# Will this change to a Trainium2 kernel pass its check?

The kernel runs 4 model parts in a row (aimv2, gmlpb, mamba370, rnnt) on the 8 cores of one Trainium2 chip. It is written with Tile and Bass and kept as a source tree under src/, which a build step joins into one file. The check builds it, runs it in the instruction-level simulator with the race detector on, and compares the outputs with a reference. The source before the change passes.

## The change

~~~diff
--- a/src/aimv2/attention.py
+++ b/src/aimv2/attention.py
@@ -43,8 +43,8 @@
         self.env.nc.tensor.transpose(out=self.back, in_=self.o[:], identity=self.env.consts.ident[:])
     def emit(self):
         self.env.nc.scalar.copy(out=self.out, in_=self.back.rearrange("p (c n) -> p c n", c=self.out.shape[1]))
-def pipelined(env, qkv, mix, tiles):
-    blocks = [Block(env, qkv, mix, i, 3 * (n % 2), (6, 7)) for n, i in enumerate(tiles)]
+def pipelined(env, qkv, jobs):
+    blocks = [Block(env, qkv, mix, i, 3 * (n % 2), (6, 7)) for n, (mix, i) in enumerate(jobs)]
     for b in blocks[:2]:
         b.scores()
         b.top_of_row()
@@ -64,8 +64,10 @@
         if n:
             blocks[n - 1].emit()
         b.divide()
+        yield n
     b.turn_back(b.ps[1])
     b.emit()
+    yield n + 1
 def in_background(env, qkv, mix, tiles):
     for i in tiles:
         b = Block(env, qkv, mix, i, 4, (7, 7))
--- a/src/aimv2/mlp.py
+++ b/src/aimv2/mlp.py
@@ -1,6 +1,6 @@
 from src.aimv2.config import DK, GROUP, HT, LOADS
 from src.common.env import ACT, ALU
-from src.common.tables import EXP_TANH, use
+from src.common.tables import EXP_TANH, LOG_EXP, use
 N = 96
 def silu_times(env, out, tmp, gate, up):
     nc = env.nc
@@ -35,7 +35,9 @@
                     w, m = self.w[m0 + i]
                     for k in range(DK):
                         nc.tensor.matmul(ps[:, j, i, :], w[:, j, k, 128 * m : 128 * m + 128], h2[:, k, :], start=k == 0, stop=k == DK - 1)
+            env.background("c", 1)
             silu_times(env, self.hid[:, m0 : m0 + GROUP, :], env.tile("act_ab")[:], ps[:, 0], ps[:, 1])
+        use(env, LOG_EXP)
         for _ in self.project(0, 3):
             pass
         return self.y0T
--- a/src/aimv2/mlp_tp.py
+++ b/src/aimv2/mlp_tp.py
@@ -30,7 +30,7 @@
                         yield
             silu_times(env, hid[:n, m, :], env.tile("act_c")[:n], *(p[:n].rearrange("p r c -> p (r c)") for p in ps))
             yield
-        banks, part = env.banks([5, 6]), env.tile("part_c")
+        banks, part = env.banks([4, 5]), env.tile("part_c")
         for d in range(DK):
             ps = banks.tile([128, CORES, C])
             for m, (_, n) in enumerate(TP_TILES):
--- a/src/aimv2/norm_in.py
+++ b/src/aimv2/norm_in.py
@@ -39,24 +39,23 @@
         for j, ps in enumerate(self.ps):
             at = 128 * (2 * pair + j)
             self.env.nc.vector.tensor_copy(out=self.qkv.hT[:, :, at : at + 128], in_=ps[:])
-    def run(self):
+    def run(self, before_last):
         env, qkv, pairs = self.env, self.qkv, TILES // 2
         use(env, LOG_EXP)
-        warm(env, 14)
+        warm(env, 11)
         for n in range(pairs):
             self.squares(n)
-            qkv.store()
             if n:
                 self.store(n - 1)
             self.scale(n)
             self.turn()
-            if n == 1:
+            if n == 0:
                 qkv.fold()
-            if n < 2:
-                warm(env, 5)
+            if n < 3:
+                warm(env, (6, 11, 4)[n])
             qkv.after_pair(n - 1)
+        before_last()
         self.store(pairs - 1)
-        qkv.store()
         qkv.after_pair(pairs - 1)
         qkv.store()
 def own_x(env, part):
--- a/src/aimv2/oproj.py
+++ b/src/aimv2/oproj.py
@@ -1,22 +1,26 @@
 from src.aimv2.config import D, DK, HEADS, PARTS
-from src.common.env import ALU
-from src.common.norms import rms_scale
+from src.common.env import ACT, ALU
+from src.common.norms import rsqrt
 def oproj(env, part, w_o, got, xT, vec, banks, rms_bank):
     nc, n = env.nc, PARTS[part][0]
     x2, xg, sq, rs, h2 = (env.tile(f"{k}_{part}") for k in ("x2", "xg", "sq", "rs", "h2"))
-    first = None
-    for bank, d0 in zip(banks, (0, DK // 2)):
-        ps = env.bank(bank, [128, DK // 2, n])
-        for d in range(DK // 2):
-            at = 128 * (d0 + d)
+    total, half, first = env.bank(rms_bank, [128, n]), DK // 2, None
+    for j in range(2):
+        ps, cut = env.bank(banks[j], [128, half, n]), slice(half * j, half * j + half)
+        for d in range(half):
+            at = 128 * (half * j + d)
             for k in range(HEADS):
                 nc.tensor.matmul(ps[:, d, :], w_o[:, k, at : at + 128], got[:, k, :], start=k == 0, stop=k == HEADS - 1)
-        cut = slice(d0, d0 + DK // 2)
         ins = nc.vector.tensor_tensor(out=x2[:, cut], in0=ps[:], in1=xT[:, cut], op=ALU.add)
         first = first or ins
+        nc.scalar.activation(out=sq[:, cut], in_=x2[:, cut], func=ACT.Square)
+        for d in range(half * j, half * j + half):
+            nc.vector.tensor_scalar(out=xg[:, d, :], in0=x2[:, d, :], scalar1=vec.col("g_m", d), scalar2=None, op0=ALU.mult)
     for d in range(DK):
-        nc.vector.tensor_scalar(out=xg[:, d, :], in0=x2[:, d, :], scalar1=vec.col("g_m", d), scalar2=None, op0=ALU.mult)
-    rms_scale(env, env.bank(rms_bank, [128, n])[:], sq[:], rs[:], x2[:], DK, D)
-    nc.vector.tensor_tensor(out=h2[:], in0=xg[:], in1=rs[:].unsqueeze(1).to_broadcast([128, DK, n]), op=ALU.mult)
+        nc.tensor.matmul(total[:], env.consts.ones[:], sq[:, d, :], start=d == 0, stop=d == DK - 1)
+    rsqrt(env, rs[:], total[:], 1.0 / D)
+    for j in range(2):
+        cut = slice(half * j, half * j + half)
+        nc.vector.tensor_tensor(out=h2[:, cut], in0=xg[:, cut], in1=rs[:].unsqueeze(1).to_broadcast([128, half, n]), op=ALU.mult)
     return x2, h2, first
 
--- a/src/aimv2/plan.py
+++ b/src/aimv2/plan.py
@@ -9,37 +9,37 @@
         "g_a16": Buf([128, DK], BF16, "start", "a_norm"),
         "g_a": Buf([128, DK], F32, "start", "a_norm"),
         "x_rs": Buf([128, 2], F32, "start", "a_norm", 4),
-        "hT": Buf([128, DK, T], BF16, "a_norm", "a_oproj"),
-        "w_qkv": Buf([128, 3, DK, E], BF16, "start", "a_oproj"),
-        "qT": Buf([128, T], BF16, "a_qkv", "m_in"),
-        "kT": Buf([128, T], BF16, "a_qkv", "m_in"),
-        "v": Buf([128, TILES, E], BF16, "a_qkv", "m_in"),
-        "att_p": Buf([128, T], BF16, "a_att", "m_in", 2),
-        "att_pt": Buf([128, TILES, 128], BF16, "a_att", "m_in", 2),
-        "att_s": Buf([128, 4], F32, "a_att", "m_in", 4),
-        "att_o": Buf([128, E], BF16, "a_att", "m_in", 2),
-        "w_o": Buf([128, HEADS, 1024], BF16, "a_norm", "m_in"),
+        "hT": Buf([128, DK, T], BF16, "a_norm", "a_att"),
+        "w_qkv": Buf([128, 3, DK, E], BF16, "start", "a_att"),
+        "qT": Buf([128, T], BF16, "a_qkv", "g_in"),
+        "kT": Buf([128, T], BF16, "a_qkv", "g_in"),
+        "v": Buf([128, TILES, E], BF16, "a_qkv", "g_in"),
+        "att_p": Buf([128, T], BF16, "a_att", "g_in", 2),
+        "att_pt": Buf([128, TILES, 128], BF16, "a_att", "g_in", 2),
+        "att_s": Buf([128, 4], F32, "a_att", "g_in", 4),
+        "att_o": Buf([128, E], BF16, "a_att", "g_in", 2),
+        "w_o": Buf([128, HEADS, 1024], BF16, "a_norm", "g_spat"),
         "w_dn0": Buf([128, HT, 512], BF16, "a_qkv", "a_mlp"),
         "w_dn1": Buf([128, HT, 512], BF16, "m_out", "end"),
         "hid_ab": Buf([128, HT, 96], BF16, "a_mlp", "end"),
         "act_ab": Buf([128, 2, 96], F32, "a_mlp", "a_mlp", 3),
-        "w_guC": Buf([128, 2, DK, 352], BF16, "m_mix", "r_mlp"),
-        "w_dnC": Buf([128, 3, 1024], BF16, "m_mix", "end"),
-        "h2_c_all": Buf([128, DK, 512], BF16, "m_mix", "r_mlp"),
-        "act_c": Buf([128, 512], F32, "r_rec", "end", 2),
-        "hid_c": Buf([128, 3, 512], BF16, "r_in", "end"),
+        "w_guC": Buf([128, 2, DK, 352], BF16, "g_out", "r_mlp"),
+        "w_dnC": Buf([128, 3, 1024], BF16, "g_out", "end"),
+        "h2_c_all": Buf([128, DK, 512], BF16, "g_out", "r_mlp"),
+        "act_c": Buf([128, 512], F32, "m_in", "end", 2),
+        "hid_c": Buf([128, 3, 512], BF16, "m_in", "end"),
         "part_c": Buf([128, 8, DK, 64], BF16, "r_mlp", "end"),
         "sums_c": Buf([128, 8, DK, 64], BF16, "r_mlp", "end"),
     }
     for i, (_, n) in enumerate(LOADS):
         b[f"w_gu{i}"] = Buf([128, 2, DK, 128 * n], BF16, "a_norm", "a_mlp")
-    for part, att, o, up, end in (("ab", "a_att", "a_oproj", "a_mlp", "end"), ("c", "a_oproj", "m_in", "m_mix", "end")):
+    for part, att, o, up, end in (("ab", "a_att", "a_oproj", "a_mlp", "end"), ("c", "a_att", "g_in", "m_in", "end")):
         n = PARTS[part][0]
         b |= {
             f"x_own_{part}": Buf([n, 1024], BF16, "a_norm", "a_att"),
-            f"xT_{part}": Buf([128, DK, n], BF16, "a_att", up),
+            f"xT_{part}": Buf([128, DK, n], BF16, "a_norm" if part == "ab" else "a_att", up),
             f"mix_{part}": Buf([128, HEADS, n], BF16, att, up),
-            f"got_{part}": Buf([128, HEADS, n], BF16, o, up),
+            f"got_{part}": Buf([128, HEADS, n], BF16, "start" if part == "ab" else o, up),
             f"x2_{part}": Buf([128, DK, n], F32, o, end),
             f"xg_{part}": Buf([128, DK, n], BF16, o, up),
             f"sq_{part}": Buf([128, DK, n], BF16, o, up),
@@ -49,5 +49,5 @@
         }
         for half in range(2):
             b[f"y0_{part}{half}"] = Buf([n, 512], BF16, "g_in" if part == "ab" else "r_in", "end")
-    return b | vectors.bufs("aimv2", 8, "start", "a_att", "m_in")
+    return b | vectors.bufs("aimv2", 8, "start", "a_att", "g_in")
 
--- a/src/aimv2/qkv.py
+++ b/src/aimv2/qkv.py
@@ -12,9 +12,9 @@
         self.gain16, self.gain = self.env.tile("g_a16"), self.env.tile("g_a")
         self.env.stream.load(self.gain16[:], self.env.ins["aimv2_g_a"].rearrange("(p k) -> p k", k=DK))
     def fold(self):
-        self.env.nc.vector.tensor_copy(out=self.gain[:], in_=self.gain16[:])
+        self.env.nc.gpsimd.tensor_copy(out=self.gain[:], in_=self.gain16[:])
         for k in range(DK):
-            self.env.nc.vector.tensor_scalar(out=self.w[:, :, k, :], in0=self.w[:, :, k, :], scalar1=self.gain[:, k : k + 1], scalar2=None, op0=ALU.mult)
+            self.env.nc.gpsimd.tensor_scalar(out=self.w[:, :, k, :], in0=self.w[:, :, k, :], scalar1=self.gain[:, k : k + 1], scalar2=None, op0=ALU.mult)
     def project(self, j, t0, n):
         nc, ps, dst = self.env.nc, self.banks.tile([128, 512]), (self.qT, self.kT)[j]
         for k in range(DK):
@@ -43,9 +43,8 @@
         self.banks = self.env.banks([6, 7])
         for tiles in (range(4), range(4, 8), range(8, 10)):
             self.value(tiles)
-        self.project(0, 512, 256)
+        self.project(0, 512, 512)
         self.store()
-    def query_c(self):
-        self.project(0, 768, 512)
+        self.project(0, 1024, 256)
         self.store()
 
--- a/src/aimv2/stages.py
+++ b/src/aimv2/stages.py
@@ -21,28 +21,27 @@
         for key, tiles in (("k", (2, 3)), ("q", (4, 5)), ("v", (6, 7, 8, 9))):
             qkv.load(key)
             norm.load(tiles)
-        self.vec.load()
         env.load_pid()
         own = {"ab": own_x(env, "ab")}
+        self.vec.load()
         self.mlp.load_up(0, 1)
-        self.w_o, self.mix = env.tile("w_o"), env.tile("mix_ab")
+        self.w_o, self.got, self.mix = env.tile("w_o"), env.tile("got_ab"), {p: env.tile(f"mix_{p}") for p in PARTS}
         env.stream.load(self.w_o[:], env.ins["aimv2_w_o"].rearrange("(k p) d -> p k d", p=128))
         own["c"] = own_x(env, "c")
-        self.mlp.load_up(1, 3)
-        norm.run()
-        pipelined(env, qkv, self.mix, PARTS["ab"][1])
-        self.vec.turn(7)
-        self.xT = {"ab": own_xT(env, "ab", own["ab"], 6), "c": own_xT(env, "c", own["c"], 7)}
+        self.mlp.load_up(1, 5)
+        self.xT = {}
+        norm.run(lambda: self.xT.update(ab=own_xT(env, "ab", own["ab"], 6)))
+        for n in pipelined(env, qkv, [(self.mix["ab"], i) for i in range(6)] + [(self.mix["c"], i) for i in (6, 7)]):
+            if n == 6:
+                exchange(env, [(self.got[:], self.mix["ab"][:])], rearrange="R p S k -> S p R k")
+        self.xT["c"] = own_xT(env, "c", own["c"], 3)
+        self.vec.turn(4)
     def cross(self):
-        env, got = self.env, self.env.tile("got_ab")
-        exchange(env, [(got[:], self.mix[:])], rearrange="R p S k -> S p R k")
-        self.qkv.query_c()
-        mix_c = env.tile("mix_c")
-        env.background.add("c", in_background(env, self.qkv, mix_c, PARTS["c"][1]))
-        env.background.add("c", self.rest_of_c(mix_c))
-        env.background("c", 3)
-        self.x2, self.h2, first = oproj(env, "ab", self.w_o, got, self.xT["ab"], self.vec, [0, 1], 2)
+        env = self.env
+        self.x2, self.h2, first = oproj(env, "ab", self.w_o, self.got, self.xT["ab"], self.vec, [0, 1], 2)
         env.stream.hold(first)
+        env.background.add("c", in_background(env, self.qkv, self.mix["c"], (8, 9)))
+        env.background.add("c", self.rest_of_c())
     def feed_forward(self):
         env = self.env
         env.y0T = self.mlp.run(self.h2, self.x2)
@@ -56,9 +55,9 @@
         yield from self.mlp.project(1, 7)
         send(env, "ab", rows(env, "ab", env.y0T, 1, 7), 1, "bg")
         yield
-    def rest_of_c(self, mix):
+    def rest_of_c(self):
         env, got = self.env, self.env.tile("got_c")
-        exchange(env, [(got[:], mix[:])], "bg", rearrange="R p S k -> S p R k")
+        exchange(env, [(got[:], self.mix["c"][:])], "bg", rearrange="R p S k -> S p R k")
         yield
         x2, h2, _ = oproj(env, "c", self.w_o, got, self.xT["c"], self.vec, [4, 5], 6)
         yield
--- a/src/mamba370/conv.py
+++ b/src/mamba370/conv.py
@@ -2,7 +2,7 @@
 from src.common.tables import SILU, use
 from src.mamba370.config import T, TAPS
 def conv(env, prm, u, c):
-    nc, ps = env.nc, env.bank(4 + c % 2, [128, T])
+    nc, ps = env.nc, env.bank(6 + c % 2, [128, T])
     use(env, SILU)
     for j in range(TAPS):
         nc.tensor.matmul(ps[:], prm.diag[:, c, j, :], u[:, c, j : j + T], start=j == 0, stop=j == TAPS - 1)
--- a/src/mamba370/plan.py
+++ b/src/mamba370/plan.py
@@ -13,7 +13,7 @@
         "m_heads": Buf([128, 3, MYH], F32, "g_in", "m_mix"),
         "m_small": Buf([128, 3, MYH], BF16, "g_in", "m_in"),
         "m_skip": Buf([128, 2, 128], BF16, "g_in", "m_mix"),
-        "m_w_o": Buf([128, INNER // 128, OUT], BF16, "g_in", "r_rec"),
+        "m_w_o": Buf([128, INNER // 128, OUT], BF16, "g_spat", "r_rec"),
         "m_junk": Buf([64, 512], BF16, "m_in", "m_in"),
         "m_rs": Buf([64, 1], F32, "m_in", "m_in"),
         "m_h_rows": Buf([64, 512], BF16, "m_in", "m_in"),
--- a/src/rnnt/plan.py
+++ b/src/rnnt/plan.py
@@ -3,15 +3,15 @@
 from src.rnnt.config import D, DK, HID, HT, SEQS, STEPS, T
 def bufs():
     b = vectors.bufs("rnnt", 32, "g_in", "r_in", "end")
-    for key, k, n, born, dies in (("w_in", DK, 1536, "g_in", "r_in"), ("w_back", DK, 1536, "g_in", "r_rec"), ("w_o", DK, D, "m_out", "end"), ("w_mup", DK, HID, "m_out", "end"), ("w_mdown", HT, D, "m_out", "end")):
+    for key, k, n, born, dies in (("w_in", DK, 1536, "g_out", "r_in"), ("w_back", DK, 1536, "g_out", "r_rec"), ("w_o", DK, D, "m_out", "end"), ("w_mup", DK, HID, "m_out", "end"), ("w_mdown", HT, D, "m_out", "end")):
         b[f"r_{key}"] = Buf([128, k, n], BF16, born, dies)
     for key in ("state", "r", "z", "n", "d"):
         b[f"r_{key}"] = Buf([128, DK, SEQS], F32, "r_rec", "r_rec", 2)
     for gate in "rz":
         b[f"r_drive_{gate}"] = Buf([128, 2, STEPS, DK, SEQS], BF16, "r_in", "r_rec")
     return b | {
-        "r_h0": Buf([SEQS, D], BF16, "g_in", "r_in"),
-        "r_b_in": Buf([1, 1536], BF16, "g_in", "r_in"),
+        "r_h0": Buf([SEQS, D], BF16, "g_out", "r_in"),
+        "r_b_in": Buf([1, 1536], BF16, "g_out", "r_in"),
         "r_h0T": Buf([128, DK, SEQS], BF16, "r_in", "r_rec"),
         "r_trail": Buf([128, DK, STEPS, SEQS], BF16, "r_rec", "end"),
         "r_x": Buf([128, DK, T], F32, "r_mlp", "end"),
--- a/src/schedule.py
+++ b/src/schedule.py
@@ -5,6 +5,7 @@
 from src.common.background import Background
 from src.common.env import Env
 from src.common.stream import Stream
+from src.common.warm import warm
 from src.gmlpb import plan as gmlpb_plan
 from src.gmlpb.stages import Gmlpb
 from src.mamba370 import plan as mamba_plan
@@ -24,36 +25,37 @@
             aimv2, gmlpb, mamba, rnnt = Aimv2(env), Gmlpb(env), Mamba(env), Rnnt(env)
             aimv2.attend()
             aimv2.cross()
-            aimv2.mlp.load_up(3, 6)
+            aimv2.mlp.load_up(5, 6)
             gmlpb.prm.load()
             gmlpb.prm.load_pos()
             aimv2.mlp.load_down(0)
             aimv2.feed_forward()
             mamba.prm.load()
             gmlpb.prm.load_out()
-            rnnt.prm.load()
             gmlpb.enter(aimv2.first_rows)
-            bg("c", 5)
+            bg("c", 1)
+            warm(env, 10, 0)
             gmlpb.project()
             bg.add("m", mamba.prm.prepare())
-            bg("c", 5)
             bg("m", 4)
+            bg("c", 1)
             gmlpb.spatial()
-            mamba.prm.load_out(0, 6)
+            mamba.prm.load_out(0, 8)
             bg.finish("m")
-            bg("c", 5)
             gmlpb.finish()
+            rnnt.prm.load()
             mamba.enter()
-            bg("c", 4)
+            bg("c", 1)
+            warm(env, 10, 0)
             mamba.scan()
-            mamba.prm.load_out(6, 16)
+            mamba.prm.load_out(8, 16)
             for _ in mamba.prm.prepare_out():
                 pass
-            bg("c", 1)
+            bg("c", 12)
             mamba.finish()
             rnnt.prm.fetch("w_o", "w_mup", "w_mdown")
             aimv2.mlp.load_down(1)
-            bg("c", 1)
+            bg("c", 3)
             bg.add("y2", mamba.rest())
             rnnt.recur()
             rnnt.finish()
~~~

## Review

The diff moves the lifetimes of many Buf entries in three plan files, such as w_o, got_ab and act_c, and it shifts the c background steps between stages. Where are the stage names such as g_in, g_spat and m_in ordered, and which file turns a Buf lifetime into an address?

~~~text
$ grep -rnE 'g_spat|Buf\b.*:|class |\.place|def (bank|banks|tile|background|finish|hold)\b' src
src/aimv2/stages.py:11:class Aimv2:
src/aimv2/norm_in.py:10:class NormIn:
src/aimv2/mlp.py:10:class Mlp:
src/aimv2/mlp_tp.py:7:class MlpTp:
src/aimv2/attention.py:10:class Block:
src/aimv2/qkv.py:3:class Qkv:
src/aimv2/qkv.py:42:    def finish(self):
src/schedule.py:15:STAGES = "start a_norm a_qkv a_att a_oproj a_mlp g_in g_spat g_out m_in m_mix m_out r_in r_rec r_mlp end".split()
src/common/arena.py:7:class Buf:
src/common/arena.py:31:class Arena:
src/common/arena.py:35:    def tile(self, name, shape=None):
src/common/arena.py:40:    def bank(self, i, shape, dtype=F32):
src/common/arena.py:43:class Banks:
src/common/arena.py:46:    def tile(self, shape, dtype=F32):
src/common/stream.py:3:class Stream:
src/common/stream.py:11:    def hold(self, after):
src/common/consts.py:13:class Consts:
src/common/vectors.py:3:    return {f"{name}_rows": Buf([128, 128], BF16, "start", turned), f"{name}_cols": Buf([128, n], F32, born, dies)}
src/common/vectors.py:8:class Vectors:
src/common/env.py:5:class Env:
src/common/env.py:21:    def banks(self, banks):
src/common/background.py:1:class Background:
src/common/background.py:14:    def finish(self, name):
src/gmlpb/params.py:6:class Params:
src/gmlpb/stages.py:9:class Gmlpb:
src/gmlpb/stages.py:34:    def finish(self):
src/gmlpb/plan.py:8:        "g_w_in": Buf([128, DK, 2, MY], BF16, "g_in", "g_spat"),
src/gmlpb/plan.py:11:        "g_b_u": Buf([P, 2], F32, "g_in", "g_spat"),
src/gmlpb/plan.py:12:        "g_b_side": Buf([1, MY], BF16, "g_in", "g_spat"),
src/gmlpb/plan.py:13:        "g_gain": Buf([128, 2, MY], BF16, "a_oproj", "g_spat"),
src/gmlpb/plan.py:14:        "g_b_pos": Buf([1, T], BF16, "a_oproj", "g_spat"),
src/gmlpb/plan.py:16:        "g_w_posT": Buf([128, TILES, T], BF16, "g_in", "g_spat"),
src/gmlpb/plan.py:23:        "g_h_all": Buf([128, 8, DK, N], BF16, "g_in", "g_spat"),
src/gmlpb/plan.py:25:        "g_side": Buf([128, TILES, MY], BF16, "g_in", "g_spat"),
src/gmlpb/plan.py:27:        "g_st_all": Buf([128, 8, TILES * 6], F32, "g_in", "g_spat"),
src/gmlpb/plan.py:28:        "g_u": Buf([P, 2, 8, N], BF16, "g_in", "g_spat"),
src/gmlpb/plan.py:29:        "g_mv": Buf([128, TILES, 2], F32, "g_spat", "g_spat"),
src/gmlpb/plan.py:30:        "g_rs": Buf([128, TILES], F32, "g_spat", "g_spat"),
src/gmlpb/plan.py:31:        "g_nrm": Buf([128, TILES, MY], BF16, "g_spat", "g_spat"),
src/gmlpb/plan.py:32:        "g_prod": Buf([P, 2, 8, N], BF16, "g_spat", "g_out"),
(55 lines in all)
~~~

The grep showed the stage order at src/schedule.py:15 and class Arena at src/common/arena.py:31, beside Banks at line 43. How does arena.py place a Buf, and does it check overlap by lifetime?

~~~text
$ cat -n src/common/arena.py | sed -n '1,60p'
1	from dataclasses import dataclass
2	from math import prod
3	from concourse import mybir
4	BF16, F32 = mybir.dt.bfloat16, mybir.dt.float32
5	LIMIT, BANK = 206 * 1024, 2048
6	@dataclass
7	class Buf:
8	    shape: list
9	    dtype: object
10	    born: str
11	    dies: str
12	    slots: int = 1
13	    @property
14	    def bytes(self):
15	        size = prod(self.shape[1:]) * (2 if self.dtype == BF16 else 4)
16	        return (size + 31) // 32 * 32 * self.slots
17	def place(bufs, stages):
18	    at, done = {}, []
19	    for name, b in sorted(bufs.items(), key=lambda kv: (-kv[1].bytes, kv[0])):
20	        lo, hi = stages.index(b.born), stages.index(b.dies)
21	        assert lo <= hi, name
22	        off = 0
23	        for o, size, l, h in sorted(done):
24	            if l <= hi and lo <= h and o < off + b.bytes and off < o + size:
25	                off = o + size
26	        at[name] = off
27	        done.append((off, b.bytes, lo, hi))
28	    top = max(o + s for o, s, _, _ in done)
29	    assert top <= LIMIT, f"SBUF plan needs {top} of {LIMIT} bytes"
30	    return at
31	class Arena:
32	    def __init__(self, env, stages, bufs):
33	        self.bufs, self.at, self.count = bufs, place(bufs, stages), {}
34	        self.sbuf, self.psum = env.pool("arena"), env.psum_pool("banks")
35	    def tile(self, name, shape=None):
36	        b, n = self.bufs[name], self.count.get(name, 0)
37	        self.count[name] = n + 1
38	        off = self.at[name] + b.bytes // b.slots * (n % b.slots)
39	        return self.sbuf.tile(list(shape or b.shape), b.dtype, offset=off, name=f"{name}_{n}")
40	    def bank(self, i, shape, dtype=F32):
41	        n = self.count[i] = self.count.get(i, 0) + 1
42	        return self.psum.tile(list(shape), dtype, offset=BANK * i, name=f"bank{i}_{n}")
43	class Banks:
44	    def __init__(self, arena, banks):
45	        self.arena, self.banks, self.n = arena, list(banks), 0
46	    def tile(self, shape, dtype=F32):
47	        self.n += 1
48	        return self.arena.bank(self.banks[(self.n - 1) % len(self.banks)], shape, dtype)
~~~

The lines showed that place() asserts the byte limit and avoids overlap by declared stage, and that tile() and bank() put a fresh tile at a fixed offset, with no check that the stage is current. Hazards to weigh include: (a) the byte limit; (b) a tile used past its dies stage or before its born stage; (c) a bank held across a background step; (d) queue order. Where do stages begin in src/schedule.py?

~~~text
$ cat -n src/schedule.py | sed -n '12,66p'
12	from src.rnnt import plan as rnnt_plan
13	from src.rnnt.stages import Rnnt
14	E = mybir.EngineType
15	STAGES = "start a_norm a_qkv a_att a_oproj a_mlp g_in g_spat g_out m_in m_mix m_out r_in r_rec r_mlp end".split()
16	def run(tc, ins, outs):
17	    bufs = consts.BUFS | aimv2_plan.bufs() | gmlpb_plan.bufs() | mamba_plan.bufs() | rnnt_plan.bufs()
18	    with Env(tc, ins, outs, STAGES, bufs) as env:
19	        env.stream, env.background = Stream(env), Background()
20	        bg = env.background
21	        with tc.manual_schedule(engines={E.PE, E.Activation, E.DVE, E.SP}):
22	            vectors.clear_rows(env, ("aimv2", "gmlpb", "mamba", "rnnt"))
23	            env.consts = consts.Consts(env)
24	            aimv2, gmlpb, mamba, rnnt = Aimv2(env), Gmlpb(env), Mamba(env), Rnnt(env)
25	            aimv2.attend()
26	            aimv2.cross()
27	            aimv2.mlp.load_up(3, 6)
28	            gmlpb.prm.load()
29	            gmlpb.prm.load_pos()
30	            aimv2.mlp.load_down(0)
31	            aimv2.feed_forward()
32	            mamba.prm.load()
33	            gmlpb.prm.load_out()
34	            rnnt.prm.load()
35	            gmlpb.enter(aimv2.first_rows)
36	            bg("c", 5)
37	            gmlpb.project()
38	            bg.add("m", mamba.prm.prepare())
39	            bg("c", 5)
40	            bg("m", 4)
41	            gmlpb.spatial()
42	            mamba.prm.load_out(0, 6)
43	            bg.finish("m")
44	            bg("c", 5)
45	            gmlpb.finish()
46	            mamba.enter()
47	            bg("c", 4)
48	            mamba.scan()
49	            mamba.prm.load_out(6, 16)
50	            for _ in mamba.prm.prepare_out():
51	                pass
52	            bg("c", 1)
53	            mamba.finish()
54	            rnnt.prm.fetch("w_o", "w_mup", "w_mdown")
55	            aimv2.mlp.load_down(1)
56	            bg("c", 1)
57	            bg.add("y2", mamba.rest())
58	            rnnt.recur()
59	            rnnt.finish()
60	            gmlpb.emit()
61	            for name in ("rest", "c"):
62	                bg.finish(name)
~~~

The hunk for src/aimv2/stages.py moves the exchange of got_ab and both registrations of background c. What does rest_of_c hold across yields, and where does the old code place the collectives?

~~~text
$ cat -n src/aimv2/stages.py | sed -n '11,84p'
11	class Aimv2:
12	    def __init__(self, env):
13	        self.env, ins = env, env.ins
14	        self.vec = Vectors(env, "aimv2", [("g_m", ins["aimv2_g_m"], 128)])
15	        self.qkv, self.mlp = Qkv(env), Mlp(env)
16	    def attend(self):
17	        env, qkv = self.env, self.qkv
18	        norm = NormIn(env, qkv)
19	        norm.load([0, 1])
20	        qkv.load_gain()
21	        for key, tiles in (("k", (2, 3)), ("q", (4, 5)), ("v", (6, 7, 8, 9))):
22	            qkv.load(key)
23	            norm.load(tiles)
24	        self.vec.load()
25	        env.load_pid()
26	        own = {"ab": own_x(env, "ab")}
27	        self.mlp.load_up(0, 1)
28	        self.w_o, self.mix = env.tile("w_o"), env.tile("mix_ab")
29	        env.stream.load(self.w_o[:], env.ins["aimv2_w_o"].rearrange("(k p) d -> p k d", p=128))
30	        own["c"] = own_x(env, "c")
31	        self.mlp.load_up(1, 3)
32	        norm.run()
33	        pipelined(env, qkv, self.mix, PARTS["ab"][1])
34	        self.vec.turn(7)
35	        self.xT = {"ab": own_xT(env, "ab", own["ab"], 6), "c": own_xT(env, "c", own["c"], 7)}
36	    def cross(self):
37	        env, got = self.env, self.env.tile("got_ab")
38	        exchange(env, [(got[:], self.mix[:])], rearrange="R p S k -> S p R k")
39	        self.qkv.query_c()
40	        mix_c = env.tile("mix_c")
41	        env.background.add("c", in_background(env, self.qkv, mix_c, PARTS["c"][1]))
42	        env.background.add("c", self.rest_of_c(mix_c))
43	        env.background("c", 3)
44	        self.x2, self.h2, first = oproj(env, "ab", self.w_o, got, self.xT["ab"], self.vec, [0, 1], 2)
45	        env.stream.hold(first)
46	    def feed_forward(self):
47	        env = self.env
48	        env.y0T = self.mlp.run(self.h2, self.x2)
49	    def first_rows(self):
50	        self.env.y0_rows = rows(self.env, "ab", self.env.y0T, 0, 3)
51	        self.env.background.add("rest", self.rest())
52	    def rest(self):
53	        env = self.env
54	        send(env, "ab", env.y0_rows, 0, "bg")
55	        yield
56	        yield from self.mlp.project(1, 7)
57	        send(env, "ab", rows(env, "ab", env.y0T, 1, 7), 1, "bg")
58	        yield
59	    def rest_of_c(self, mix):
60	        env, got = self.env, self.env.tile("got_c")
61	        exchange(env, [(got[:], mix[:])], "bg", rearrange="R p S k -> S p R k")
62	        yield
63	        x2, h2, _ = oproj(env, "c", self.w_o, got, self.xT["c"], self.vec, [4, 5], 6)
64	        yield
65	        self.tp = MlpTp(env)
66	        self.tp.load()
67	        yield from self.tp.run(x2, h2)
68	        for half in range(2):
69	            send(env, "c", rows(env, "c", self.tp.y0T, half, 5), half, "bg")
70	            yield
~~~

The earlier grep named src/common/background.py:1 and line 14, and src/aimv2/stages.py:59-70 holds got_c, x2 and h2 across yields without naming how a step is counted. How does a count such as bg("c", 12) advance through two generators, and what happens when a list of generators runs dry?

~~~text
$ cat -n src/common/background.py | sed -n '1,20p'
1	class Background:
2	    def __init__(self):
3	        self.chains = {}
4	    def add(self, name, gen):
5	        self.chains.setdefault(name, []).append(gen)
6	    def __call__(self, name, n=1):
7	        chain = self.chains.get(name, [])
8	        while n and chain:
9	            try:
10	                next(chain[0])
11	                n -= 1
12	            except StopIteration:
13	                chain.pop(0)
14	    def finish(self, name):
15	        self(name, 10**6)
~~~

The diff moves the part_c banks from 5 and 6 to 4 and 5 in src/aimv2/mlp_tp.py, and rest_of_c yields from tp.run at src/aimv2/stages.py:67. How many yields does tp.run have, which banks does each step hold across a yield, and which tiles are made and loaded where?

~~~text
$ cat -n src/aimv2/mlp_tp.py | sed -n '1,56p'
1	from concourse import bass
2	from src.aimv2.config import DK, TP, TP_TILES
3	from src.aimv2.mlp import silu_times
4	from src.common.env import ALU
5	from src.common.exchange import exchange
6	from src.common.tokens import C, CORES
7	class MlpTp:
8	    def __init__(self, env):
9	        self.env = env
10	    def load(self):
11	        env, ins = self.env, self.env.ins
12	        self.w, self.w_dn = env.tile("w_guC"), env.tile("w_dnC")
13	        for j, key in enumerate(("gate", "up")):
14	            env.stream.load(self.w[:, j], ins[f"aimv2_w_{key}"][:, bass.ds(env.pid * TP, TP)].rearrange("(k p) h -> p k h", p=128))
15	        for m, (h0, n) in enumerate(TP_TILES):
16	            env.stream.load(self.w_dn[:n, m, :], ins["aimv2_w_down"][bass.ds(env.pid * TP + h0, n), :])
17	    def run(self, x2, h2):
18	        env, nc = self.env, self.env.nc
19	        h_all = env.tile("h2_c_all")
20	        flat = h_all[:].rearrange("p a b -> p (a b)").rearrange("p (r k n) -> p r k n", r=CORES, k=DK)
21	        exchange(env, [(flat, h2[:])], "bg", repeat="R p k n -> S p R k n")
22	        yield
23	        hid = env.tile("hid_c")
24	        for m, (h0, n) in enumerate(TP_TILES):
25	            ps = [env.bank(b, [128, CORES, C]) for b in (4, 5)]
26	            for j in range(2):
27	                for k in range(DK):
28	                    nc.tensor.matmul(ps[j][:n], self.w[:, j, k, h0 : h0 + n], flat[:, :, k, :], start=k == 0, stop=k == DK - 1)
29	                    if k % 4 == 3:
30	                        yield
31	            silu_times(env, hid[:n, m, :], env.tile("act_c")[:n], *(p[:n].rearrange("p r c -> p (r c)") for p in ps))
32	            yield
33	        banks, part = env.banks([5, 6]), env.tile("part_c")
34	        for d in range(DK):
35	            ps = banks.tile([128, CORES, C])
36	            for m, (_, n) in enumerate(TP_TILES):
37	                nc.tensor.matmul(ps[:], self.w_dn[:n, m, 128 * d : 128 * d + 128], hid[:n, m, :], start=m == 0, stop=m == 2)
38	            nc.scalar.copy(out=part[:, :, d, :], in_=ps[:])
39	            yield
40	        sums, self.y0T = env.tile("sums_c"), env.tile("y0T_c")
41	        exchange(env, [(sums[:], part[:])], "bg", rearrange="R p S d n -> S p R d n")
42	        yield
43	        ps = env.bank(4, [128, DK, C])
44	        for r in range(CORES):
45	            nc.tensor.matmul(ps[:], env.consts.ident[:], sums[:, r], start=r == 0, stop=r == CORES - 1)
46	        nc.vector.tensor_tensor(out=self.y0T[:], in0=ps[:], in1=x2[:], op=ALU.add)
47	        yield
~~~

The diff runs pipelined over eight tiles, leaves tiles 8 and 9 to in_background, and puts an exchange at n == 6 of the generator. Which steps has pipelined finished when it yields 6, so is mix_ab fully written by then, and at which points does in_background yield?

~~~text
$ cat -n src/aimv2/attention.py | sed -n '1,80p'
1	from src.aimv2.config import CHUNKS, E, T, TILES
2	from src.common.arena import BF16, F32
3	from src.common.env import ACT, ALU, AX
4	from src.common.tokens import A, B0, C0
5	HALF = TILES // 2
6	def owner_view(mix, tile):
7	    t0 = 128 * tile
8	    n, col, t0 = (64, 0, t0) if t0 < B0 else (32, A, t0 - B0) if t0 < C0 else (64, 0, t0 - C0)
9	    return mix[:, t0 // n : (t0 + 128) // n, col : col + n]
10	class Block:
11	    def __init__(self, env, qkv, mix, i, s_bank, t_banks):
12	        self.env, self.qkv, self.i, self.out = env, qkv, i, owner_view(mix, i)
13	        self.s_bank, self.t_banks = s_bank, t_banks
14	    def scores(self):
15	        env, nc, qkv = self.env, self.env.nc, self.qkv
16	        self.s, st = env.bank(self.s_bank, [128, 1536]), env.tile("att_s")
17	        self.bias, self.total, self.inv = (st[:, j : j + 1] for j in range(3))
18	        for t0, n in CHUNKS:
19	            nc.tensor.matmul(self.s[:, t0 : t0 + n], qkv.qT[:, 128 * self.i : 128 * self.i + 128], qkv.kT[:, t0 : t0 + n], start=True, stop=True)
20	    def top_of_row(self):
21	        self.env.nc.vector.tensor_reduce(out=self.bias, in_=self.s[:, :T], axis=AX.X, op=ALU.max, negate=True)
22	    def exp(self):
23	        self.p, self.pt = self.env.tile("att_p"), self.env.tile("att_pt")
24	        self.env.nc.scalar.activation(out=self.p[:], in_=self.s[:, :T], func=ACT.Exp, bias=self.bias, accum_out=self.total)
25	    def turn(self):
26	        nc, self.ps = self.env.nc, [self.env.bank(b, [128, 8, 128], BF16) for b in self.t_banks]
27	        for h, ps in enumerate(self.ps):
28	            for j in range(HALF):
29	                nc.tensor.transpose(out=ps[:, j, :], in_=self.p[:, 128 * (HALF * h + j) : 128 * (HALF * h + j + 1)], identity=self.env.consts.ident[:])
30	            nc.vector.tensor_copy(out=self.pt[:, HALF * h : HALF * h + HALF, :], in_=ps[:, :HALF, :])
31	    def values(self):
32	        nc = self.env.nc
33	        self.acc = self.ps[1][:, HALF : HALF + 2, :].rearrange("p a b -> p (a b)").bitcast(F32)
34	        for j in range(TILES):
35	            nc.tensor.matmul(self.acc, self.pt[:, j, :], self.qkv.v[:, j, :], start=j == 0, stop=j == TILES - 1)
36	    def inverse(self):
37	        self.env.nc.vector.reciprocal(out=self.inv, in_=self.total)
38	    def divide(self):
39	        self.o = self.env.tile("att_o")
40	        self.env.nc.scalar.activation(out=self.o[:], in_=self.acc, func=ACT.Copy, scale=self.inv)
41	    def turn_back(self, bank):
42	        self.back = bank[:, HALF + 2, :]
43	        self.env.nc.tensor.transpose(out=self.back, in_=self.o[:], identity=self.env.consts.ident[:])
44	    def emit(self):
45	        self.env.nc.scalar.copy(out=self.out, in_=self.back.rearrange("p (c n) -> p c n", c=self.out.shape[1]))
46	def pipelined(env, qkv, mix, tiles):
47	    blocks = [Block(env, qkv, mix, i, 3 * (n % 2), (6, 7)) for n, i in enumerate(tiles)]
48	    for b in blocks[:2]:
49	        b.scores()
50	        b.top_of_row()
51	    blocks[0].exp()
52	    qkv.finish()
53	    for n, b in enumerate(blocks):
54	        if n + 1 < len(blocks):
55	            blocks[n + 1].exp()
56	        b.turn()
57	        if n:
58	            blocks[n - 1].turn_back(b.ps[0])
59	        if n + 2 < len(blocks):
60	            blocks[n + 2].scores()
61	            blocks[n + 2].top_of_row()
62	        b.values()
63	        b.inverse()
64	        if n:
65	            blocks[n - 1].emit()
66	        b.divide()
67	    b.turn_back(b.ps[1])
68	    b.emit()
69	def in_background(env, qkv, mix, tiles):
70	    for i in tiles:
71	        b = Block(env, qkv, mix, i, 4, (7, 7))
72	        b.scores()
73	        b.top_of_row()
74	        yield
75	        b.exp()
76	        yield
77	        b.turn()
78	        yield
79	        b.values()
80	        b.inverse()
~~~

Since mamba.finish() and mamba.scan() stand on both sides of bg("c", 12) in the changed schedule, which banks do the mamba370 files take, each by its own number?

~~~text
$ grep -rnE 'banks?\(|background|bg\(|turn\(' src/mamba370
src/mamba370/params.py:36:        vec.turn(3)
src/mamba370/mix.py:14:            ps, n = self.env.bank(6 + b % 2, [128, T]), T - 128 * b
src/mamba370/mix.py:23:            ps = self.env.bank(6 + b % 2, [128, 2, 128], BF16)
src/mamba370/mix.py:42:        accs = [env.bank(c, [128, T]) for c in range(2)]
src/mamba370/norm_in.py:14:        ps, t = env.bank(bank, [128, DK, A], BF16), env.tile(name)
src/mamba370/decay.py:10:        ps = self.env.bank(0, [128, TILES, MYH])
src/mamba370/decay.py:16:        nc, ps = self.env.nc, self.env.bank(bank, [128, T])
src/mamba370/project.py:7:        self.env, self.prm, self.h, self.banks = env, prm, h_all, env.banks([1, 2, 3])
src/mamba370/project.py:11:        nc, ps, c0 = self.env.nc, self.env.bank(0, [128, TILES, MYH]), COLS["dt"][0]
src/mamba370/conv.py:5:    nc, ps = env.nc, env.bank(4 + c % 2, [128, T])
src/mamba370/emit.py:6:    nc, ps, y = env.nc, env.bank(7, [A, OUT // 128, 128], BF16), env.tile("y2")
src/mamba370/out.py:21:        rms_scale(env, env.bank(0, [128, A])[:], sq[:], self.rs[:], self.flat, KT, INNER)
src/mamba370/out.py:23:        nc, ps, y = self.env.nc, self.env.bank(1 if j == 0 else 7, [128, DK, A]), self.env.tile("m_y")
~~~

The grep gave mamba370's banks: 3 in params.py:36, 0 to 3 in project.py, 0 and 1 or 7 in out.py, 0, 1, 6 and 7 in mix.py, 0 in decay.py:10, 7 in emit.py, with conv moved to 6 and 7, so no line that gives its bank by number meets an open bank 4 or 5; norm_in.py:14 and decay.py:16 take theirs from a variable. How many loop turns does src/aimv2/mlp.py make, since the diff adds one c step to each, and which banks does it take?

~~~text
$ cat -n src/aimv2/mlp.py | sed -n '1,62p'
1	from src.aimv2.config import DK, GROUP, HT, LOADS
2	from src.common.env import ACT, ALU
3	from src.common.tables import EXP_TANH, use
4	N = 96
5	def silu_times(env, out, tmp, gate, up):
6	    nc = env.nc
7	    nc.scalar.activation(out=tmp, in_=gate, func=ACT.Tanh, scale=0.5)
8	    nc.vector.scalar_tensor_tensor(out=tmp, in0=tmp, scalar=1.0, in1=gate, op0=ALU.add, op1=ALU.mult)
9	    nc.vector.scalar_tensor_tensor(out=out, in0=tmp, scalar=0.5, in1=up, op0=ALU.mult, op1=ALU.mult)
10	class Mlp:
11	    def __init__(self, env):
12	        self.env, self.w, self.down = env, [], {}
13	    def load_up(self, first, last):
14	        env = self.env
15	        src = [env.ins[f"aimv2_w_{n}"].rearrange("(k p) h -> p k h", p=128) for n in ("gate", "up")]
16	        for i in range(first, last):
17	            m0, n = LOADS[i]
18	            w = env.tile(f"w_gu{i}")
19	            for j in range(2):
20	                env.stream.load(w[:, j], src[j][:, :, 128 * m0 : 128 * (m0 + n)])
21	            self.w += [(w, m) for m in range(n)]
22	    def load_down(self, half):
23	        w = self.down[half] = self.env.tile(f"w_dn{half}")
24	        src = self.env.ins["aimv2_w_down"].rearrange("(h p) d -> p h d", p=128)
25	        for h0 in range(0, HT, 11):
26	            self.env.stream.load(w[:, h0 : h0 + 11, :], src[:, h0 : h0 + 11, 512 * half : 512 * half + 512])
27	    def run(self, h2, x2):
28	        env, nc, banks = self.env, self.env.nc, self.env.banks([0, 1, 2])
29	        self.hid, self.y0T, self.x2 = env.tile("hid_ab"), env.tile("y0T_ab"), x2
30	        use(env, EXP_TANH)
31	        for m0 in range(0, HT, GROUP):
32	            ps = banks.tile([128, 2, GROUP, N])
33	            for j in range(2):
34	                for i in range(GROUP):
35	                    w, m = self.w[m0 + i]
36	                    for k in range(DK):
37	                        nc.tensor.matmul(ps[:, j, i, :], w[:, j, k, 128 * m : 128 * m + 128], h2[:, k, :], start=k == 0, stop=k == DK - 1)
38	            silu_times(env, self.hid[:, m0 : m0 + GROUP, :], env.tile("act_ab")[:], ps[:, 0], ps[:, 1])
39	        for _ in self.project(0, 3):
40	            pass
41	        return self.y0T
42	    def project(self, half, bank):
43	        nc, acc = self.env.nc, self.env.bank(bank, [128, 4, N])
44	        for m in range(HT):
45	            for d in range(4):
46	                nc.tensor.matmul(acc[:, d, :], self.down[half][:, m, 128 * d : 128 * d + 128], self.hid[:, m, :], start=m == 0 and d == 0, stop=m == HT - 1 and d == 3)
47	            if m == HT // 2:
48	                yield
49	        cut = slice(4 * half, 4 * half + 4)
50	        nc.vector.tensor_tensor(out=self.y0T[:, cut], in0=acc[:], in1=self.x2[:, cut], op=ALU.add)
51	        yield
~~~

The count of c steps decides whether got_c, w_guC and part_c are made inside their declared stages, and it needs HT, GROUP, DK and TP_TILES, which mlp.py and mlp_tp.py import from src/aimv2/config.py. What are these values, and how many yields follow line 80 of src/aimv2/attention.py?

~~~text
$ grep -rnE '^(.*\b(HT|GROUP|TP|TP_TILES|LOADS|PARTS|DK|HEADS|E|T|TILES)\b.* = .*)|yield|background\(' src/aimv2
src/aimv2/stages.py:41:        env.background.add("c", in_background(env, self.qkv, mix_c, PARTS["c"][1]))
src/aimv2/stages.py:43:        env.background("c", 3)
src/aimv2/stages.py:55:        yield
src/aimv2/stages.py:56:        yield from self.mlp.project(1, 7)
src/aimv2/stages.py:58:        yield
src/aimv2/stages.py:62:        yield
src/aimv2/stages.py:64:        yield
src/aimv2/stages.py:67:        yield from self.tp.run(x2, h2)
src/aimv2/stages.py:70:            yield
src/aimv2/config.py:2:T, D, DK = 1280, 1024, 8
src/aimv2/config.py:3:HEADS, E = 8, 128
src/aimv2/config.py:4:HID, HT, TP = 2816, 22, 352
src/aimv2/config.py:7:TILES = T // 128
src/aimv2/config.py:8:PARTS = {"ab": (A + B, range(0, 6)), "c": (C, range(6, 10))}
src/aimv2/config.py:9:TP_TILES = [(0, 128), (128, 128), (256, 96)]
src/aimv2/config.py:10:GROUP = 2
src/aimv2/config.py:11:LOADS = [(0, 4), (4, 4), (8, 4), (12, 4), (16, 4), (20, 2)]
src/aimv2/mlp.py:48:                yield
src/aimv2/mlp.py:51:        yield
src/aimv2/mlp_tp.py:22:        yield
src/aimv2/mlp_tp.py:30:                        yield
src/aimv2/mlp_tp.py:32:            yield
src/aimv2/mlp_tp.py:39:            yield
src/aimv2/mlp_tp.py:42:        yield
src/aimv2/mlp_tp.py:47:        yield
src/aimv2/attention.py:69:def in_background(env, qkv, mix, tiles):
src/aimv2/attention.py:74:        yield
src/aimv2/attention.py:76:        yield
src/aimv2/attention.py:78:        yield
src/aimv2/attention.py:82:        yield
src/aimv2/attention.py:85:        yield
~~~

The lines show 11 loop turns (HT 22, GROUP 2) and five yields per attention tile, so two tiles use 10 steps and step 11 makes got_c, step 13 w_guC and h2_c_all. Steps 14 to 28 are the 15 yields of the gate loop, and step 29 makes part_c before rnnt.recur(). Which late tiles share its stages, and who else calls background?

~~~text
$ grep -rnE 'background\(|^[A-Z, ]*(STEPS|INNER|SEQS|MYH|HID|OUT)[A-Z, ]* = |Buf\(.*"(m_mix|m_out|r_in|r_rec|r_mlp|end)"|born, dies in|Buf\(.*born, dies|g_w_in|g_h_all|g_u"|g_w_posT' src
src/aimv2/stages.py:41:        env.background.add("c", in_background(env, self.qkv, mix_c, PARTS["c"][1]))
src/aimv2/stages.py:43:        env.background("c", 3)
src/aimv2/config.py:4:HID, HT, TP = 2816, 22, 352
src/aimv2/plan.py:23:        "w_dn1": Buf([128, HT, 512], BF16, "m_out", "end"),
src/aimv2/plan.py:24:        "hid_ab": Buf([128, HT, 96], BF16, "a_mlp", "end"),
src/aimv2/plan.py:26:        "w_guC": Buf([128, 2, DK, 352], BF16, "m_mix", "r_mlp"),
src/aimv2/plan.py:27:        "w_dnC": Buf([128, 3, 1024], BF16, "m_mix", "end"),
src/aimv2/plan.py:28:        "h2_c_all": Buf([128, DK, 512], BF16, "m_mix", "r_mlp"),
src/aimv2/plan.py:29:        "act_c": Buf([128, 512], F32, "r_rec", "end", 2),
src/aimv2/plan.py:30:        "hid_c": Buf([128, 3, 512], BF16, "r_in", "end"),
src/aimv2/plan.py:31:        "part_c": Buf([128, 8, DK, 64], BF16, "r_mlp", "end"),
src/aimv2/plan.py:32:        "sums_c": Buf([128, 8, DK, 64], BF16, "r_mlp", "end"),
src/aimv2/plan.py:48:            f"y0T_{part}": Buf([128, DK, n], BF16, "a_mlp" if part == "ab" else "r_mlp", end),
src/aimv2/plan.py:51:            b[f"y0_{part}{half}"] = Buf([n, 512], BF16, "g_in" if part == "ab" else "r_in", "end")
src/aimv2/attention.py:69:def in_background(env, qkv, mix, tiles):
src/common/vectors.py:3:    return {f"{name}_rows": Buf([128, 128], BF16, "start", turned), f"{name}_cols": Buf([128, n], F32, born, dies)}
src/gmlpb/stages.py:15:        h, self.h_all = env.tile("g_h"), env.tile("g_h_all")
src/gmlpb/project.py:25:    nc, banks, u = env.nc, env.banks([0, 1, 2, 3]), env.tile("g_u")
src/gmlpb/plan.py:8:        "g_w_in": Buf([128, DK, 2, MY], BF16, "g_in", "g_spat"),
src/gmlpb/plan.py:16:        "g_w_posT": Buf([128, TILES, T], BF16, "g_in", "g_spat"),
src/gmlpb/plan.py:23:        "g_h_all": Buf([128, 8, DK, N], BF16, "g_in", "g_spat"),
src/gmlpb/plan.py:28:        "g_u": Buf([P, 2, 8, N], BF16, "g_in", "g_spat"),
src/gmlpb/plan.py:35:        "y1": Buf([N, D], BF16, "g_out", "r_rec"),
src/mamba370/config.py:2:HEADS, MYH, E, N = 32, 4, 64, 128
src/mamba370/config.py:3:VAL, INNER, OUT = 256, 2048, 1024
src/mamba370/plan.py:13:        "m_heads": Buf([128, 3, MYH], F32, "g_in", "m_mix"),
src/mamba370/plan.py:15:        "m_skip": Buf([128, 2, 128], BF16, "g_in", "m_mix"),
src/mamba370/plan.py:16:        "m_w_o": Buf([128, INNER // 128, OUT], BF16, "g_in", "r_rec"),
src/mamba370/plan.py:25:        "m_u": Buf([128, 4, 3 + T], BF16, "m_in", "m_mix"),
src/mamba370/plan.py:26:        "m_gate": Buf([128, 2, T], BF16, "m_in", "m_mix"),
src/mamba370/plan.py:27:        "m_dt": Buf([128, TILES, MYH], F32, "m_in", "m_mix"),
src/mamba370/plan.py:28:        "m_da": Buf([128, TILES, MYH], BF16, "m_in", "m_mix"),
src/mamba370/plan.py:29:        "m_run_r": Buf([128, TILES, MYH], F32, "m_in", "m_mix"),
src/mamba370/plan.py:30:        "m_cb": Buf([128, PACK], BF16, "m_in", "m_mix"),
src/mamba370/plan.py:31:        "m_vdt": Buf([128, TILES, VAL], BF16, "m_in", "m_mix"),
src/mamba370/plan.py:32:        "m_arg": Buf([128, T], F32, "m_mix", "m_mix", 2),
src/mamba370/plan.py:33:        "m_fade": Buf([128, PACK], BF16, "m_mix", "m_mix", 2),
src/mamba370/plan.py:34:        "m_send": Buf([128, 2, 8, 64], BF16, "m_mix", "m_out"),
src/mamba370/plan.py:35:        "m_got": Buf([128, 8, 2, 64], BF16, "m_mix", "r_rec"),
src/mamba370/plan.py:36:        "m_sq": Buf([128, 16, 64], BF16, "m_out", "m_out"),
(64 lines in all)
~~~

The lines gave m_w_o (32768 bytes per partition, dies r_rec) and left part_c born r_mlp, but stopped before rnnt, so callers of background there stay unseen. Step 29 makes part_c before mamba.rest() is added, and place() may put it over m_w_o. Does the bank 7 case at src/mamba370/out.py:23 read the out-projection weights after that point?

~~~text
$ cat -n src/mamba370/out.py | sed -n '1,45p'
1	from concourse import bass
2	from src.common.env import ALU
3	from src.common.norms import rms_scale
4	from src.common.tokens import A, SEQ
5	from src.mamba370.config import DK, INNER, T
6	KT = INNER // 128
7	def own_tokens(env, y1T_all):
8	    nc, x, nat = env.nc, env.tile("m_x"), env.tile("m_y1T_nat")
9	    nc.gpsimd.tensor_copy(out=nat[:].rearrange("p k (r n) -> p r k n", n=A), in_=y1T_all[:])
10	    pid = nc.vector.partition_id()
11	    steps = nat[:, :, :480].rearrange("p k (i s) -> p k i s", s=48)
12	    for k in range(DK):
13	        nc.vector.tensor_copy(out=x[:, k, :SEQ].rearrange("p (i j) -> p i j", j=6), in_=steps[:, k, :, bass.ds(pid * 6, 6)])
14	    nc.vector.tensor_copy(out=x[:, :, SEQ:], in_=nat[:, :, bass.ds(pid * 4 + 480, 4)])
15	    return x
16	class OutProj:
17	    def __init__(self, env, prm, got, x):
18	        self.env, self.prm, self.x, self.y2T = env, prm, x, env.tile("y2T")
19	        sq, self.rs = env.tile("m_sq"), env.tile("m_rs_o")
20	        self.flat = got[:].rearrange("p r c n -> p (r c) n")
21	        rms_scale(env, env.bank(0, [128, A])[:], sq[:], self.rs[:], self.flat, KT, INNER)
22	    def half(self, j):
23	        nc, ps, y = self.env.nc, self.env.bank(1 if j == 0 else 7, [128, DK, A]), self.env.tile("m_y")
24	        for d in range(DK):
25	            at = 128 * (DK * j + d)
26	            for k in range(KT):
27	                nc.tensor.matmul(ps[:, d, :], self.prm.w_o[:, k, at : at + 128], self.flat[:, k, :], start=k == 0, stop=k == KT - 1)
28	            yield
29	        ins = nc.vector.tensor_tensor(out=y[:], in0=ps[:], in1=self.rs[:].unsqueeze(1).to_broadcast([128, DK, A]), op=ALU.mult)
30	        if j == 0:
31	            self.env.stream.hold(ins)
32	        nc.vector.tensor_tensor(out=self.y2T[:, DK * j : DK * j + DK, :], in0=y[:], in1=self.x[:], op=ALU.add)
~~~

The lines answer yes for bank 7: half(1) reads self.prm.w_o from src/mamba370/out.py:27, one yield per d, likely inside mamba.rest(). The count of c steps puts part_c at step 29, ahead of that. Still open: the exact offsets from place(), the callers in rnnt, and the byte limit. Does the changed kernel stall on a slot wait?

## Verdict

1. The change cuts background attention to two tiles and adds one c step per turn of the Mlp.run loop: 11 turns (HT 22, GROUP 2).
2. Steps: in_background yields five times per tile (attention.py:74-85), so 10. rest_of_c gives 11 (got_c), 12 (oproj) and 13 (w_guC, h2_c_all). The gate loop takes 14 to 28 (mlp_tp.py:24-32), and 29 makes part_c.
3. Calls: 11 + 1 + 1 + 1 + 12 + 3 = 29. The old calls gave 3 + 5 + 5 + 5 + 4 + 1 + 1 = 24, with 20 for attention, which ended in the gate loop.
4. Step 29 therefore runs before rnnt.recur(), while part_c stays born r_mlp. place() (arena.py:17-30) lets it share bytes with m_w_o, 16 * 1024 * 2 = 32768 bytes, dies r_rec. half(1) reads prm.w_o at out.py:27, likely in mamba.rest(), added after step 29.
5. Step 29's scalar.copy into part_c then likely waits for later PE reads, which stand behind recurrence work that needs Activation; both engines keep program order (schedule.py:21). This weighs most.
6. Step 13 also precedes spatial, though w_guC and h2_c_all are born g_out, so g_nrm (g_spat only) may share their bytes and wait on readers at later steps. Open, and likely the same result.
7. Banks: out.py takes 0, 1 and 7, while the gate loop takes 4 and 5: closed for mamba.finish(). Rnnt banks, exact offsets and the byte limit stay open.

Forecast: deadlock.

## The check

~~~text
tile_stack_aimv2_gmlpb_mamba370_rnnt.py: 50 modules, 1547 lines
E   concourse.bass_interp.DeadlockException: Deadlock detected!
E   Tile part_c_0_2570 (needed by I-2575, InstTensorCopy from src/aimv2/mlp_tp.py:38) is waiting for a slot of tag 'offset=0 bytes=8192 bufs=1 align_bytes=32' of pool 'arena' (bufs=1); live tiles on the bytes of that tag's free slots: m_w_o_0_2007.
E   If tiles on the same bytes must be live at the same time, give one of them other bytes, for example with offset= or a larger ring window.
Core 0 deadlocked waiting for tile slot part_c_0_2570 (space=SB, bytes=1048576, tag=Some("offset=0 bytes=8192 bufs=1 align_bytes=32_arena_95")) in I-2575
(cores stuck: [0]; every core's waits and its program are in check.log)
1 failed
~~~

## Finding the cause

The output shows part_c at offset 0 waiting for m_w_o at src/aimv2/mlp_tp.py:38, which matches step 29. A cure needs to know whether rnnt also advances c while m_w_o is still live. Which lines in src/rnnt step a background, and how often?

~~~text
$ grep -rnE 'background|bg\(|bg = |yield|"y2"|"rest"|^[A-Z, ]+ = ' src/rnnt
src/rnnt/recur.py:5:    nc, trail, bg = env.nc, env.tile("r_trail"), env.background
src/rnnt/recur.py:32:        bg("y2", 1)
src/rnnt/recur.py:33:        bg("c", 1)
src/rnnt/config.py:1:STEPS, SEQS = 10, 6
src/rnnt/config.py:2:T = STEPS * SEQS
src/rnnt/config.py:3:D, DK = 512, 4
src/rnnt/config.py:4:GATES, HID, HT = 12, 2048, 16
src/rnnt/config.py:5:EPS = 1e-05
src/rnnt/mlp.py:5:    nc, col, banks, bg = env.nc, prm.vec.col, env.banks([0, 1, 2, 3]), env.background
~~~

Beside the calls in rnnt, the length of mamba.rest() decides when m_w_o is last read. Where is rest defined in src/mamba370/stages.py or elsewhere, how many yields does it hold, and which lines make m_w_o?

~~~text
$ grep -rnE 'm_w_o|def rest|half\(|def finish|yield|"y2"|send\(' src/mamba370
src/mamba370/params.py:29:            self.w_o = self.env.tile("m_w_o")
src/mamba370/params.py:39:        yield
src/mamba370/params.py:44:            yield
src/mamba370/params.py:49:            yield
src/mamba370/params.py:51:        yield
src/mamba370/params.py:65:                yield
src/mamba370/stages.py:40:    def finish(self):
src/mamba370/stages.py:42:        for _ in self.out.half(0):
src/mamba370/stages.py:45:    def rest(self):
src/mamba370/stages.py:46:        yield from self.out.half(1)
src/mamba370/stages.py:48:        yield
src/mamba370/plan.py:16:        "m_w_o": Buf([128, INNER // 128, OUT], BF16, "g_spat", "r_rec"),
src/mamba370/plan.py:41:        "y2": Buf([64, OUT], BF16, "r_rec", "end"),
src/mamba370/emit.py:6:    nc, ps, y = env.nc, env.bank(7, [A, OUT // 128, 128], BF16), env.tile("y2")
src/mamba370/emit.py:10:    to_output(env, "y2", y, seq_rows(env.outs[2]), "bg")
src/mamba370/out.py:22:    def half(self, j):
src/mamba370/out.py:28:            yield
~~~

The output says that every wait is printed in check.log. Which other instructions does check.log list as stuck?

~~~text
$ grep -rnE 'wait|slot|stuck|part_c|m_w_o' check.log
1:INFO:   [tile-sched] seeded slot tags at schedule_block entry: 202
2:Core 0, ins I-2608, InstTensorCopy from src/rnnt/drive.py:17 deadlocked waiting for instruction I-2575, InstTensorCopy from src/aimv2/mlp_tp.py:38 to start in instruction I-2608
3:Core 0, ins I-2609, InstTensorTensor from src/rnnt/drive.py:18 deadlocked waiting for instruction I-2608, InstTensorCopy from src/rnnt/drive.py:17 to complete in instruction I-2609
4:Core 0, ins I-2653, InstTensorCopy from src/rnnt/drive.py:17 deadlocked waiting for instruction I-2608, InstTensorCopy from src/rnnt/drive.py:17 to start in instruction I-2653
5:Core 0, ins I-2654, InstTensorTensor from src/rnnt/drive.py:18 deadlocked waiting for instruction I-2653, InstTensorCopy from src/rnnt/drive.py:17 to complete in instruction I-2654
6:Core 0, ins I-2654, InstTensorTensor from src/rnnt/drive.py:18 deadlocked waiting for instruction I-2609, InstTensorTensor from src/rnnt/drive.py:18 to start in instruction I-2654
7:Core 0, ins I-2656, InstLoadActFuncSet from src/common/tables.py:6 deadlocked waiting for instruction I-2653, InstTensorCopy from src/rnnt/drive.py:17 to start in instruction I-2656
8:Core 0, ins I-2658, InstMatmult from src/rnnt/recur.py:17 deadlocked waiting for instruction I-2608, InstTensorCopy from src/rnnt/drive.py:17 to complete in instruction I-2658
9:Core 0, ins I-2659, InstMatmult from src/rnnt/recur.py:17 deadlocked waiting for instruction I-2609, InstTensorTensor from src/rnnt/drive.py:18 to complete in instruction I-2659
10:Core 0, ins I-2659, InstMatmult from src/rnnt/recur.py:17 deadlocked waiting for instruction I-2658, InstMatmult from src/rnnt/recur.py:17 to start in instruction I-2659
11:Core 0, ins I-2660, InstMatmult from src/rnnt/recur.py:20 deadlocked waiting for instruction I-2659, InstMatmult from src/rnnt/recur.py:17 to start in instruction I-2660
12:Core 0, ins I-2661, InstMatmult from src/rnnt/recur.py:20 deadlocked waiting for instruction I-2659, InstMatmult from src/rnnt/recur.py:17 to start in instruction I-2661
13:Core 0, ins I-2661, InstMatmult from src/rnnt/recur.py:20 deadlocked waiting for instruction I-2660, InstMatmult from src/rnnt/recur.py:20 to start in instruction I-2661
14:Core 0, ins I-2662, InstMatmult from src/rnnt/recur.py:20 deadlocked waiting for instruction I-2659, InstMatmult from src/rnnt/recur.py:17 to start in instruction I-2662
15:Core 0, ins I-2662, InstMatmult from src/rnnt/recur.py:20 deadlocked waiting for instruction I-2661, InstMatmult from src/rnnt/recur.py:20 to start in instruction I-2662
16:Core 0, ins I-2663, InstMatmult from src/rnnt/recur.py:20 deadlocked waiting for instruction I-2659, InstMatmult from src/rnnt/recur.py:17 to start in instruction I-2663
17:Core 0, ins I-2663, InstMatmult from src/rnnt/recur.py:20 deadlocked waiting for instruction I-2662, InstMatmult from src/rnnt/recur.py:20 to start in instruction I-2663
[cut]
~~~

The greps show recur.py:32-33 stepping y2 and c once each per step (STEPS 10), and half(1) yielding once per d, so c step 30 also runs before the last read of m_w_o. check.log shows drive.py:17 waiting behind mlp_tp.py:38. Which banks does recur take, and is the c call on line 33 conditional?

~~~text
$ cat -n src/rnnt/recur.py | sed -n '1,45p'
1	from src.common.env import ACT, ALU
2	from src.common.tables import SIGMOID, use
3	from src.rnnt.config import DK, SEQS, STEPS
4	def recur(env, prm, drive):
5	    nc, trail, bg = env.nc, env.tile("r_trail"), env.background
6	    use(env, SIGMOID)
7	    old = prm.h0T[:]
8	    for i in range(STEPS):
9	        prev = prm.h0T[:] if i == 0 else trail[:, :, i - 1, :]
10	        at = slice(SEQS * i, SEQS * i + SEQS)
11	        back = {}
12	        for gate, g0, bank in (("r", 0, 1), ("n", 8, 0), ("z", 4, 3)):
13	            ps = env.bank(bank, [128, DK, SEQS])
14	            back[gate] = ps[:]
15	            if gate != "n":
16	                for j in range(2):
17	                    nc.tensor.matmul(ps[:], env.consts.ident[:], drive[gate][:, j, i], start=j == 0, stop=False)
18	            for g in range(DK):
19	                for k in range(DK):
20	                    nc.tensor.matmul(ps[:, g, :], prm.w_back[:, k, 128 * (g0 + g) : 128 * (g0 + g) + 128], prev[:, k, :], start=gate == "n" and g == k == 0, stop=g == k == DK - 1)
21	        r, n, z, d, state = (env.tile(f"r_{k}") for k in ("r", "n", "z", "d", "state"))
22	        nc.scalar.activation(out=r[:], in_=back["r"], func=ACT.Sigmoid)
23	        nc.vector.tensor_tensor(out=n[:], in0=back["n"], in1=r[:], op=ALU.mult)
24	        nc.vector.tensor_tensor(out=n[:], in0=n[:], in1=drive["n"][:, :, at], op=ALU.add)
25	        nc.scalar.activation(out=n[:], in_=n[:], func=ACT.Tanh)
26	        nc.scalar.activation(out=z[:], in_=back["z"], func=ACT.Sigmoid)
27	        nc.vector.tensor_tensor(out=d[:], in0=old, in1=n[:], op=ALU.subtract)
28	        nc.vector.tensor_tensor(out=d[:], in0=d[:], in1=z[:], op=ALU.mult)
29	        nc.vector.tensor_tensor(out=trail[:, :, i, :], in0=d[:], in1=n[:], op=ALU.add)
30	        nc.vector.tensor_tensor(out=state[:], in0=d[:], in1=n[:], op=ALU.add)
31	        old = state[:]
32	        bg("y2", 1)
33	        bg("c", 1)
34	    return trail
~~~

The lines of recur.py answer the count of c steps in the recurrence; the placement side is open. Smaller tiles move when part_c gets an earlier birth, and w_guC, w_dnC and h2_c_all are made at step 13 ahead of gmlpb.spatial(). Which gmlpb tiles live in g_spat?

~~~text
$ cat -n src/gmlpb/plan.py | sed -n '1,45p'
1	from src.common import vectors
2	from src.common.arena import BF16, F32, Buf
3	from src.gmlpb.config import D, DK, MY, P, T, TILES
4	N = 96
5	def bufs():
6	    return vectors.bufs("gmlpb", 10, "a_oproj", "g_in", "g_in") | {
7	        "g_w_raw": Buf([128, DK, 2, MY], BF16, "a_oproj", "g_in"),
8	        "g_w_in": Buf([128, DK, 2, MY], BF16, "g_in", "g_spat"),
9	        "g_b_a": Buf([128, DK], BF16, "g_in", "g_in"),
10	        "g_b_row": Buf([1, MY], BF16, "a_oproj", "g_in"),
11	        "g_b_u": Buf([P, 2], F32, "g_in", "g_spat"),
12	        "g_b_side": Buf([1, MY], BF16, "g_in", "g_spat"),
13	        "g_gain": Buf([128, 2, MY], BF16, "a_oproj", "g_spat"),
14	        "g_b_pos": Buf([1, T], BF16, "a_oproj", "g_spat"),
15	        "g_wp": Buf([128, TILES, T], BF16, "a_oproj", "g_in"),
16	        "g_w_posT": Buf([128, TILES, T], BF16, "g_in", "g_spat"),
17	        "g_w_out": Buf([P, 16, D], BF16, "g_in", "g_out"),
18	        "g_b_out": Buf([128, D], BF16, "g_in", "g_out"),
19	        "g_ln_c": Buf([128, DK, N], BF16, "g_in", "g_in"),
20	        "g_ln_sq": Buf([128, DK, N], BF16, "g_in", "g_in"),
21	        "g_ln_rs": Buf([128, N], F32, "g_in", "g_in"),
22	        "g_h": Buf([128, DK, N], BF16, "g_in", "g_in"),
23	        "g_h_all": Buf([128, 8, DK, N], BF16, "g_in", "g_spat"),
24	        "g_h_nat": Buf([128, DK, T], BF16, "g_in", "g_in"),
25	        "g_side": Buf([128, TILES, MY], BF16, "g_in", "g_spat"),
26	        "g_st": Buf([128, TILES, 6], F32, "g_in", "g_in"),
27	        "g_st_all": Buf([128, 8, TILES * 6], F32, "g_in", "g_spat"),
28	        "g_u": Buf([P, 2, 8, N], BF16, "g_in", "g_spat"),
29	        "g_mv": Buf([128, TILES, 2], F32, "g_spat", "g_spat"),
30	        "g_rs": Buf([128, TILES], F32, "g_spat", "g_spat"),
31	        "g_nrm": Buf([128, TILES, MY], BF16, "g_spat", "g_spat"),
32	        "g_prod": Buf([P, 2, 8, N], BF16, "g_spat", "g_out"),
33	        "g_got": Buf([P, 8, 2, N], BF16, "g_spat", "g_out"),
34	        "g_base": Buf([N, D], F32, "g_spat", "g_out"),
35	        "y1": Buf([N, D], BF16, "g_out", "r_rec"),
36	    }
~~~

More tiles of the late stages are declared in rnnt/plan.py, where the diff moved several births. Which of its tiles are alive from r_in to the end?

~~~text
$ cat -n src/rnnt/plan.py | sed -n '1,40p'
1	from src.common import vectors
2	from src.common.arena import BF16, F32, Buf
3	from src.rnnt.config import D, DK, HID, HT, SEQS, STEPS, T
4	def bufs():
5	    b = vectors.bufs("rnnt", 32, "g_in", "r_in", "end")
6	    for key, k, n, born, dies in (("w_in", DK, 1536, "g_out", "r_in"), ("w_back", DK, 1536, "g_out", "r_rec"), ("w_o", DK, D, "m_out", "end"), ("w_mup", DK, HID, "m_out", "end"), ("w_mdown", HT, D, "m_out", "end")):
7	        b[f"r_{key}"] = Buf([128, k, n], BF16, born, dies)
8	    for key in ("state", "r", "z", "n", "d"):
9	        b[f"r_{key}"] = Buf([128, DK, SEQS], F32, "r_rec", "r_rec", 2)
10	    for gate in "rz":
11	        b[f"r_drive_{gate}"] = Buf([128, 2, STEPS, DK, SEQS], BF16, "r_in", "r_rec")
12	    return b | {
13	        "r_h0": Buf([SEQS, D], BF16, "g_out", "r_in"),
14	        "r_b_in": Buf([1, 1536], BF16, "g_out", "r_in"),
15	        "r_h0T": Buf([128, DK, SEQS], BF16, "r_in", "r_rec"),
16	        "r_trail": Buf([128, DK, STEPS, SEQS], BF16, "r_rec", "end"),
17	        "r_x": Buf([128, DK, T], F32, "r_mlp", "end"),
18	        "r_xb": Buf([128, DK, T], BF16, "r_mlp", "r_mlp"),
19	        "r_h": Buf([128, DK, T], BF16, "r_mlp", "r_mlp"),
20	        "r_hid": Buf([128, HT, T], BF16, "r_mlp", "end"),
21	        "r_ln_c": Buf([128, DK, T], BF16, "r_mlp", "r_mlp"),
22	        "r_ln_sq": Buf([128, DK, T], BF16, "r_mlp", "r_mlp"),
23	        "r_ln_rs": Buf([128, T], F32, "r_mlp", "r_mlp"),
24	        "y3T": Buf([128, DK, T], BF16, "r_mlp", "end"),
25	        "y3": Buf([T, D], BF16, "r_mlp", "end"),
26	    }
~~~

The late rnnt tiles come from rnnt/plan.py; the earlier grep of late tiles stopped at mamba370/plan.py:36. Which mamba tiles die in m_out or r_rec, so that an earlier birth of part_c and sums_c must keep clear of them, and do any of them outlive step 29?

~~~text
$ cat -n src/mamba370/plan.py | sed -n '1,45p'
1	from src.common import vectors
2	from src.common.arena import BF16, F32, Buf
3	from src.mamba370.config import DK, INNER, MYH, OUT, PACK, T, TAPS, TILES, VAL, WIDTH
4	def bufs():
5	    sp = {f"m_sp{i}": Buf([128, TILES, MYH], F32, "m_in", "m_in") for i in range(2)}
6	    return sp | vectors.bufs("mamba", 32, "g_in", "g_spat", "r_rec") | {
7	        "m_raw": Buf([128, 2, DK, WIDTH], BF16, "g_in", "m_in"),
8	        "m_low": Buf([128, WIDTH], F32, "g_in", "m_in", 2),
9	        "m_g_a16": Buf([128, 2, DK], BF16, "g_in", "m_in"),
10	        "m_g_a": Buf([128, 2, DK], F32, "g_in", "m_in"),
11	        "m_w": Buf([128, DK, WIDTH], BF16, "g_in", "m_in"),
12	        "m_diag": Buf([128, 4, TAPS, 128], BF16, "g_in", "m_in"),
13	        "m_heads": Buf([128, 3, MYH], F32, "g_in", "m_mix"),
14	        "m_small": Buf([128, 3, MYH], BF16, "g_in", "m_in"),
15	        "m_skip": Buf([128, 2, 128], BF16, "g_in", "m_mix"),
16	        "m_w_o": Buf([128, INNER // 128, OUT], BF16, "g_spat", "r_rec"),
17	        "m_junk": Buf([64, 512], BF16, "m_in", "m_in"),
18	        "m_rs": Buf([64, 1], F32, "m_in", "m_in"),
19	        "m_h_rows": Buf([64, 512], BF16, "m_in", "m_in"),
20	        "m_h": Buf([128, DK, 64], BF16, "m_in", "m_in"),
21	        "m_y1T": Buf([128, DK, 64], BF16, "m_in", "m_in"),
22	        "m_h_all": Buf([128, 8, DK, 64], BF16, "m_in", "m_in"),
23	        "m_y1T_all": Buf([128, 8, DK, 64], BF16, "m_in", "m_in"),
24	        "m_y1T_nat": Buf([128, DK, T], BF16, "m_in", "m_in"),
25	        "m_u": Buf([128, 4, 3 + T], BF16, "m_in", "m_mix"),
26	        "m_gate": Buf([128, 2, T], BF16, "m_in", "m_mix"),
27	        "m_dt": Buf([128, TILES, MYH], F32, "m_in", "m_mix"),
28	        "m_da": Buf([128, TILES, MYH], BF16, "m_in", "m_mix"),
29	        "m_run_r": Buf([128, TILES, MYH], F32, "m_in", "m_mix"),
30	        "m_cb": Buf([128, PACK], BF16, "m_in", "m_mix"),
31	        "m_vdt": Buf([128, TILES, VAL], BF16, "m_in", "m_mix"),
32	        "m_arg": Buf([128, T], F32, "m_mix", "m_mix", 2),
33	        "m_fade": Buf([128, PACK], BF16, "m_mix", "m_mix", 2),
34	        "m_send": Buf([128, 2, 8, 64], BF16, "m_mix", "m_out"),
35	        "m_got": Buf([128, 8, 2, 64], BF16, "m_mix", "r_rec"),
36	        "m_sq": Buf([128, 16, 64], BF16, "m_out", "m_out"),
37	        "m_rs_o": Buf([128, 64], F32, "m_out", "r_rec"),
38	        "m_x": Buf([128, DK, 64], BF16, "m_in", "r_rec"),
39	        "m_y": Buf([128, 4, 64], F32, "m_out", "r_rec", 2),
40	        "y2T": Buf([128, OUT // 128, 64], BF16, "m_out", "end"),
41	        "y2": Buf([64, OUT], BF16, "r_rec", "end"),
42	    }
~~~

The lines answer that c on recur.py:33 is unconditional and that recur takes banks 0, 1 and 3. No tile that dies in r_in or r_rec is barred from part_c's bytes while it is born r_mlp. The mamba tile m_y has four d slices, so half(1) likely yields four times. Do births that fit the new steps of c end the wait?

The build stops at part_c, placed at offset 0 on the bytes of the live m_w_o, for the copy at src/aimv2/mlp_tp.py:38. The changed bg counts give 11 + 1 + 1 + 1 + 12 + 3 = 29 steps of c before rnnt.recur(), and step 29 makes part_c. The plan still says r_mlp, so place() allowed the overlap with m_w_o, which dies in r_rec. The copy on Activation waits for half(1) (out.py:27), whose matmuls are stepped inside recur (recur.py:32). check.log shows drive.py:17 behind that copy and the recur matmuls behind drive.py:17. The bg("c", 12) and bg("c", 3) lines set it off. Recur then steps c ten times, so sums_c and y0T_c, made at step 37, have the same outdated birth.

~~~diff
--- a/src/aimv2/plan.py
+++ b/src/aimv2/plan.py
@@ -28,8 +28,8 @@
         "h2_c_all": Buf([128, DK, 512], BF16, "g_out", "r_mlp"),
         "act_c": Buf([128, 512], F32, "m_in", "end", 2),
         "hid_c": Buf([128, 3, 512], BF16, "m_in", "end"),
-        "part_c": Buf([128, 8, DK, 64], BF16, "r_mlp", "end"),
-        "sums_c": Buf([128, 8, DK, 64], BF16, "r_mlp", "end"),
+        "part_c": Buf([128, 8, DK, 64], BF16, "m_out", "end"),
+        "sums_c": Buf([128, 8, DK, 64], BF16, "r_rec", "end"),
     }
     for i, (_, n) in enumerate(LOADS):
         b[f"w_gu{i}"] = Buf([128, 2, DK, 128 * n], BF16, "a_norm", "a_mlp")
@@ -45,7 +45,7 @@
             f"sq_{part}": Buf([128, DK, n], BF16, o, up),
             f"rs_{part}": Buf([128, n], F32, o, up),
             f"h2_{part}": Buf([128, DK, n], BF16, o, up),
-            f"y0T_{part}": Buf([128, DK, n], BF16, "a_mlp" if part == "ab" else "r_mlp", end),
+            f"y0T_{part}": Buf([128, DK, n], BF16, "a_mlp" if part == "ab" else "r_rec", end),
         }
         for half in range(2):
             b[f"y0_{part}{half}"] = Buf([n, 512], BF16, "g_in" if part == "ab" else "r_in", "end")
~~~

The build likely gets past part_c, since place() now keeps it, sums_c and y0T_c off the bytes of m_w_o, and the outputs likely match. The risk left is that moved smaller tiles, such as w_dnC, now meet g_spat tiles made after step 13, or that the byte limit is passed.

~~~text
tile_stack_aimv2_gmlpb_mamba370_rnnt.py: 50 modules, 1547 lines
Relative error of output 0 in the simulator: 3.546e-03
Relative error of output 1 in the simulator: 5.558e-03
Relative error of output 2 in the simulator: 7.279e-03
Relative error of output 3 in the simulator: 8.578e-03
1 passed
~~~

The fix was run again with one part left out at a time (lines of the changed kernel):
- src/aimv2/plan.py:31: needed; without it: E   concourse.bass_interp.DeadlockException: Deadlock detected!
- src/aimv2/plan.py:48: not needed, the check passes without it.

What is left of the fix, which passes:

~~~diff
--- a/src/aimv2/plan.py
+++ b/src/aimv2/plan.py
@@ -28,8 +28,8 @@
         "h2_c_all": Buf([128, DK, 512], BF16, "g_out", "r_mlp"),
         "act_c": Buf([128, 512], F32, "m_in", "end", 2),
         "hid_c": Buf([128, 3, 512], BF16, "m_in", "end"),
-        "part_c": Buf([128, 8, DK, 64], BF16, "r_mlp", "end"),
-        "sums_c": Buf([128, 8, DK, 64], BF16, "r_mlp", "end"),
+        "part_c": Buf([128, 8, DK, 64], BF16, "m_out", "end"),
+        "sums_c": Buf([128, 8, DK, 64], BF16, "r_rec", "end"),
     }
     for i, (_, n) in enumerate(LOADS):
         b[f"w_gu{i}"] = Buf([128, 2, DK, 128 * n], BF16, "a_norm", "a_mlp")
~~~

## Why

Background attention is cut to two tiles and chain c takes 29 steps before rnnt.recur(); step 29 makes part_c (src/aimv2/mlp_tp.py:33). src/aimv2/plan.py still had it born in r_mlp, so place() was free to put it on bytes of m_w_o, which dies in r_rec. The failed build shows part_c's copy (mlp_tp.py:38) waiting for the live m_w_o; check.log shows src/rnnt/drive.py:17 behind that copy and recur's matmuls behind drive.py:17. half(1) (src/mamba370/out.py:27) reads m_w_o in steps that recur takes after such matmuls (recur.py:32). With part_c born in m_out and sums_c in r_rec the check passed; without that hunk it deadlocked; the runs do not separate the two births. In these runs, part_c made before m_w_o's last reads failed with birth r_mlp and held with birth m_out beside sums_c in r_rec; made after recur, it held with r_mlp.

Read before the verdict: src/common/arena.py:1-60, src/schedule.py:12-66, src/aimv2/stages.py:11-84, src/common/background.py:1-20, src/aimv2/mlp_tp.py:1-56, src/aimv2/attention.py:1-80, src/aimv2/mlp.py:1-62, src/mamba370/out.py:1-45.
